# Will this change to a Trainium2 kernel pass its check?

The kernel runs 3 model parts in a row (wan, longf, mobilellm) on the 8 cores of one Trainium2 chip. It is written with Tile and Bass and kept as a source tree under src/, which a build step joins into one file. The check builds it, runs it in the instruction-level simulator with the race detector on, and compares the outputs with a reference. The source before the change passes.

## The change

~~~diff
--- a/src/common/consts.py
+++ b/src/common/consts.py
@@ -5,7 +5,7 @@
 def bufs(stages):
     last = stages[-1]
     return [
-        Buf("tables", (128, 2, 128), F32, stages[0], stages[1]),
+        Buf("tables", (128, 2, 128), F32, stages[0], "w_att"),
         Buf("ident", (128, 128), BF16, stages[0], last),
         Buf("turn", (128, 128), BF16, stages[0], last),
         Buf("half", (128, 128), BF16, stages[0], last),
--- a/src/longf/layer.py
+++ b/src/longf/layer.py
@@ -13,7 +13,8 @@
     x = a["l_x"]
     half = lambda v, t: v[:, :, TILE * t:TILE * t + TILE]
     z = [sublayer.start_sum(ctx, half(x, t), "b_o") for t in range(2)]
-    play((qkv.project(ctx), None), (beside, None))
+    project = qkv.project(ctx)
+    play((project, 1), (beside, 1), (project, 1), (beside, 1), (project, None), (beside, None))
     net.land(ctx.halo_k, nc.tensor)
     mix, x1, hid = ([a.next(n) for _ in range(2)] for n in ("l_mix", "l_x1", "l_hid"))
     look = attention.attend(ctx, mix)
--- a/src/mobilellm/sublayer.py
+++ b/src/mobilellm/sublayer.py
@@ -82,5 +82,5 @@
         cols = slice(WIDTH * c, WIDTH * c + WIDTH)
         nc.vector.tensor_add(y[:, cols], x1[:, cols], got[:, 0, :])
         done(c)
-    yield from share_and_add(ctx, "m_down", "m_part", "m_in_d", 3, product, finish, add)
+    yield from share_and_add(ctx, "m_down", "m_part", "m_in_d", 3, product, finish, add, lag=1)
 
--- a/src/schedule.py
+++ b/src/schedule.py
@@ -26,14 +26,14 @@
     arena = Arena(sbuf, [*ring_bufs(stages, "w_cross"), *consts.bufs(stages), *wan_plan.bufs(), *longf_plan.bufs(stages[0]), *mobilellm_plan.bufs(stages[0])], stages)
     ctx = Ctx(nc, tc, ins, outs, arena, Banks(psum))
     ctx.net, ctx.rank, ctx.tables = Net(tc), nc.partition_id(), Tables(nc)
-    ctx.stream = Stream(tc, arena, wan_plan.loads(ins) + longf_plan.loads(ins) + mobilellm_plan.loads(ins), "w_up.4")
+    ctx.stream = Stream(tc, arena, wan_plan.loads(ins, ctx.rank) + longf_plan.loads(ins) + mobilellm_plan.loads(ins), "w_up.4")
     holds = [nc.dram_tensor(f"y{i}_hold", shape, BF16) for i, shape in enumerate(([1024, 1536], [640, 768]))]
     with tc.manual_schedule():
         ctx.consts = consts.Consts(ctx)
         handed = []
-        wan.run(ctx, lambda c: (longf_qkv.halo_buffers(c), mobilellm.clear_first(c)), lambda: (longf_start.fetches(ctx), mobilellm_start.fetches(ctx)),
+        rest = wan.run(ctx, lambda c: (longf_qkv.halo_buffers(c), mobilellm.clear_first(c)), lambda: (longf_start.fetches(ctx), mobilellm_start.fetches(ctx)),
                 chain(longf.prepare(ctx), mobilellm.prepare(ctx)), lambda: handed.append(longf_handover.send(ctx)))
-        longf.run(ctx, handed[0], wan_output.rows(ctx), lambda: handed.append(mobilellm_handover.send_columns(ctx)))
+        longf.run(ctx, handed[0], chain(rest, wan_output.rows(ctx)), lambda: handed.append(mobilellm_handover.send_columns(ctx)))
         longf_output.rows(ctx)
         rows = mobilellm_handover.send_rows(ctx)
         h = mobilellm_handover.columns(ctx, handed[1])
--- a/src/wan/layer.py
+++ b/src/wan/layer.py
@@ -7,33 +7,34 @@
     clear_first(ctx)
     start.inputs(ctx)
     ctx.stream.ahead(3)
-    start.source_vectors(ctx)
     start.vectors(ctx)
     ctx.stream.ahead(4)
     start.memory_rows(ctx)
-    ctx.stream.ahead(3)
+    start.source_vectors(ctx)
+    ctx.stream.ahead(1)
     start.more_vectors(ctx)
     fetch_more()
     ctx.consts.cast()
     mod.activate(ctx)
+    mod.condition(ctx)
+    part, res = mod.own_part(ctx, ["w_mod_a"]), [a.next("x0h") for _ in range(2)]
     for t in range(2):
         ln1.stats(ctx, t)
-    mod.condition(ctx)
-    part = mod.own_part(ctx)
-    for t in range(2):
-        ln1.normalize(ctx, t)
-        next(part)
-    res = [a.next("x0h") for _ in range(2)]
-    ln1.residual(ctx, 0, res[0])
+    ln1.normalize(ctx, 0)
     drain(part)
-    sent = mod.post(ctx)
+    ln1.normalize(ctx, 1)
     start.products(ctx)
-    start.source_products(ctx)
-    start.rotary(ctx)
-    ln1.residual(ctx, 1, res[1])
-    mod.land(ctx, sent)
+    drain(mod.land(ctx, 0, ctx.nc.tensor))
     ln1.modulate(ctx)
     return res
+def after_keys(ctx, res):
+    start.rotary(ctx)
+    yield
+    for t in range(2):
+        ln1.residual(ctx, t, res[t])
+        yield
+    start.source_products(ctx)
+    yield
 def keys(ctx):
     a, nc, vec = ctx.arena, ctx.nc, ctx.vecs["early"]
     sq, sums = a.next("sq"), []
@@ -72,17 +73,20 @@
     yield from source.project(ctx)
     ctx.source_sent = source.send(ctx)
 def before_out(ctx):
-    mod.biases(ctx)
-    yield
+    yield from mod.own_part(ctx, ["w_mod_b.0", "w_mod_b.1"])
     yield from source.finish(ctx, ctx.source_sent)
     ctx.net.retire("source", ctx.nc.vector)
+    yield from mod.land(ctx, 24, ctx.nc.tensor)
+    mod.biases(ctx)
     yield
 def run(ctx, clear_first, fetch_more, prepare, half_done):
     a, net, nc = ctx.arena, ctx.net, ctx.nc
     ctx.k_in, ctx.v_in, ctx.sums = [a.next("k_in") for _ in range(3)], [a.next("v_in") for _ in range(3)], {}
     res = begin(ctx, clear_first, fetch_more)
-    k, v = keys(ctx), values(ctx)
-    play((k, HEADS + 2), (v, 2), (k, None), (v, None), (queries(ctx), None), (source_positions(ctx), None))
+    k, v, small = keys(ctx), values(ctx), after_keys(ctx, res)
+    play((k, 1), (small, 1), (k, HEADS + 1), (small, 1), (v, 2), (k, None), (v, None), (small, 1), (queries(ctx), None), (small, None))
+    ctx.stream.hold(net, ctx.arrivals[-1])
+    drain(source_positions(ctx))
     ctx.vecs["wan"].turn(TURN)
     proj.query_scale(ctx, "q", ctx.q_sums, a["qstat"], a["qstat_in"], a["rq"])
     pieces = before_out(ctx)
@@ -97,15 +101,16 @@
     play((look, 3))
     for t in ctx.arrivals[3:]:
         net.land(t, nc.tensor)
-    play((look, 4), (pieces, 1), (look, 3), (out[0], 1), (look, 1), (out[0], 1), (look, 1), (out[0], 1), (look, 1), (out[0], 1), (look, 1),
-         (out[0], 1), (look, 1), (out[0], 1), (pieces, 1), (look, None), (out[0], 1), (pieces, 1), (query[0], 1))
+    play((look, 2), (pieces, 1), (look, 1), (pieces, 2), (look, 1), (pieces, 1), (look, 1), (pieces, 1), (look, 1), (pieces, 2), (look, 1), (pieces, 2),
+         (look, 1), (pieces, None), (out[0], 1), (look, 1), (out[0], 1), (look, 1), (out[0], 1), (look, 1), (out[0], 1), (look, 1),
+         (out[0], 1), (look, 1), (out[0], 1), (look, None), (out[0], 1), (query[0], 1))
     for name in ("k_near", "k_far", "k_hop", "v_near", "v_far", "v_hop"):
         net.retire(name, nc.tensor)
     mix2, xb2 = [a.next("mixT") for _ in range(2)], [a.next("x2") for _ in range(2)]
     seek = [cross.attend(ctx, t, cq[t], stat[t], stat_in[t], rc[t], mix2[t]) for t in range(2)]
     out2 = [reduce.attention_out(ctx, t, "w_co", mix2[t], xb2[t], "in_co", res=xb[t], bias_row=2) for t in range(2)]
     norm = [ffn.norm(ctx, t, xb2[t]) for t in range(2)]
-    play((query[0], 1), (pieces, None), (out[1], 1), (query[0], 2), (out[1], 1), (query[0], 1), (out[1], 1), (seek[0], 1), (out[1], 1), (seek[0], 3),
+    play((query[0], 1), (out[1], 1), (query[0], 2), (out[1], 1), (query[0], 1), (out[1], 1), (seek[0], 1), (out[1], 1), (seek[0], 3),
          (out[1], 1), (seek[0], 1), (out[1], 1), (seek[0], 1), (out[1], 1), (query[1], 1), (seek[0], 1), (query[1], 2), (seek[0], None),
          (out2[0], 1), (query[1], 1), (out2[0], 1), (query[1], 1), (out2[0], 1), (seek[1], 1), (out2[0], 1),
          (seek[1], 3), (out2[0], 1), (seek[1], 1), (out2[0], 1), (seek[1], 1), (out2[0], 1), (norm[0], 1), (seek[1], 1), (norm[0], 1),
@@ -115,5 +120,7 @@
     play((up[0], 3), (out2[1], 1), (up[0], 1), (out2[1], 1), (up[0], 1), (out2[1], 1), (norm[1], 1), (up[0], 1), (norm[1], 1),
          (ffn.halve(ctx, 0, xb2[0]), None), (up[0], 1), (norm[1], 1), (up[0], 1), (norm[1], None), (up[0], None), (ffn.halve(ctx, 1, xb2[1]), None), (prepare, 1),
          (up[1], 3), (prepare, 1), (up[1], 3), (prepare, None), (up[1], None))
-    drain(ffn.down(ctx, half_done))
+    down = ffn.down(ctx, half_done)
+    play((down, 6))
+    return down
 
--- a/src/wan/mod.py
+++ b/src/wan/mod.py
@@ -14,37 +14,40 @@
     rows = ctx.arena["cond_rows"]
     ctx.tables.use(SILU)
     ctx.nc.scalar.activation(rows[:], rows[:], ACT.Silu)
-def own_part(ctx):
-    nc, a = ctx.nc, ctx.arena
-    cond, ps = a["condT"], ctx.banks.take((0,), (128, 9), F32)
-    for c in range(3):
-        w = ctx.stream.get(f"w_mod.{c}", shape=(12, 384))
+def own_part(ctx, slots):
+    nc, a, n = ctx.nc, ctx.arena, 3 * len(slots)
+    cond, ps, own, rows = a["condT"], ctx.banks.take((0,), (128, n), F32), a.next("mod_own"), a.next("mod_rows")
+    for c, slot in enumerate(slots):
+        w = ctx.stream.get(slot, shape=(12, 384))
         for j in range(3):
             accumulate(nc, ps[:, 3 * c + j:3 * c + j + 1],
                        [(w[:, k, 128 * j:128 * j + 128], cond[:, k:k + 1]) for k in range(KT)])
-        yield
-    nc.vector.tensor_add(a["mod_own"][:], ps[:], ctx.vecs["b_mod"].col("b_mod", 0, 9))
-    ps = ctx.banks.take((1,), (9, 128), F32)
-    nc.tensor.transpose(ps[:], a["mod_own"][:], ctx.consts.exact[:])
-    nc.vector.tensor_copy(a["mod_rows"][:], ps[:])
     yield
-def post(ctx):
-    dst, src = ctx.arena["mods_rows"], ctx.arena["mod_rows"]
-    return ctx.net.post("mod", lambda r: [Send(q, dst[9 * r:9 * r + 9, :], src[:], 8) for q in range(RANKS)], [dst], [src])
-def land(ctx, t):
-    nc, a = ctx.nc, ctx.arena
-    ctx.net.land(t, nc.tensor)
-    ps = ctx.banks.take((1,), (128, 72), F32)
-    nc.tensor.transpose(ps[:], a["mods_rows"][:], ctx.consts.exact[:72, :72])
-    nc.vector.tensor_copy(a["mods"][:], ps[:])
-    for i in range(2):
-        nc.vector.tensor_scalar(a["mod_plus"][:, i, :], mod(ctx, 3 * i + 1, 0, KT), 1.0, None, op0=ALU.add)
+    nc.vector.tensor_copy(own[:, 0:n], ps[:])
+    yield
+    ps = ctx.banks.take((0,), (n, 128), F32)
+    nc.tensor.transpose(ps[:], own[:, 0:n], ctx.consts.exact[:])
+    yield
+    nc.vector.tensor_copy(rows[0:n], ps[:])
+    dst = a.next("mods_rows")
+    ctx.mod_sent = n, dst, ctx.net.post(f"mod{n}", lambda r: [Send(q, dst[n * r:n * r + n, :], rows[0:n], 8) for q in range(RANKS)], [dst], [rows])
+    yield
+def land(ctx, at, engine):
+    nc, a, (n, rows, t) = ctx.nc, ctx.arena, ctx.mod_sent
+    ctx.net.land(t, engine)
+    ps = ctx.banks.take((0,), (128, RANKS * n), F32)
+    nc.tensor.transpose(ps[:], rows[0:RANKS * n], ctx.consts.exact[:RANKS * n, :RANKS * n])
+    yield
+    nc.vector.tensor_add(a["mods"][:, at:at + RANKS * n], ps[:], ctx.vecs["b_mod"].col("b_mod", at, RANKS * n))
+    i = 0 if at == 0 else 1
+    nc.vector.tensor_scalar(a["mod_plus"][:, i, :], mod(ctx, 3 * i + 1, 0, KT), 1.0, None, op0=ALU.add)
+    ctx.net.retire(f"mod{n}", nc.vector)
+    yield
 def biases(ctx):
     nc, a, vec = ctx.nc, ctx.arena, ctx.vecs["wan"]
     for i, (k, b) in enumerate(((2, "b_o"), (5, "b_down"))):
         nc.vector.scalar_tensor_tensor(a["mod_bias"][:, i, :], mod(ctx, k, 0, KT), 0.5, vec.col(b, 0, KT), op0=ALU.mult, op1=ALU.mult)
     nc.vector.tensor_scalar(a["mod_bias"][:, 2, :], vec.col("b_co", 0, KT), 0.5, None, op0=ALU.mult)
-    ctx.net.retire("mod", nc.vector)
 def mod(ctx, i, k=0, n=1):
     a = 12 * i + k
     return ctx.arena["mods"][:, a:a + n]
--- a/src/wan/plan.py
+++ b/src/wan/plan.py
@@ -1,3 +1,4 @@
+from concourse import bass
 from src.common.arena import Buf
 from src.common.stream import Load, tall
 from src.common.types import BF16, F32
@@ -6,16 +7,16 @@
 def bufs():
     s = "w_start"
     return [
-        Buf("cond_rows", (12, 128), BF16, s, s), Buf("condT", (128, 12), BF16, s, s),
-        Buf("b_vrows", (16, 128), BF16, s, s), Buf("b_vcols", (128, 16), F32, s, s),
+        Buf("cond_rows", (12, 128), BF16, s, s), Buf("condT", (128, 12), BF16, s, "w_att"),
+        Buf("b_vrows", (72, 128), BF16, s, s), Buf("b_vcols", (128, 72), F32, s, "w_att"),
         Buf("e_vrows", (24, 128), BF16, s, "w_mod"), Buf("e_vcols", (128, 24), F32, s, "w_q"),
         Buf("w_vrows", (96, 128), BF16, s, "w_mem"), Buf("w_vcols", (128, 96), F32, s, "w_down"),
         Buf("s_vrows", (8, 128), BF16, s, "w_mod"), Buf("s_vcols", (128, 8), F32, s, "w_mem"),
         Buf("bg", (128, 12), F32, s, "w_q"), Buf("gg", (128, 2), F32, s, "w_mem"), Buf("bg_source", (128, 2), F32, s, "w_mem"),
-        Buf("mod_own", (128, 9), F32, s, "w_mod"), Buf("mod_rows", (9, 128), F32, s, "w_att"),
-        Buf("mods_rows", (72, 128), F32, s, "w_mod"), Buf("mods", (128, 72), F32, s, "w_down"),
+        Buf("mod_own", (128, 6), F32, s, "w_att", copies=2), Buf("mod_rows", (6, 128), F32, s, "w_att", copies=2),
+        Buf("mods_rows", (48, 128), F32, s, "w_att", copies=2), Buf("mods", (128, 72), F32, s, "w_down"),
         Buf("mod_plus", (128, 2, KT), F32, s, "w_up"), Buf("mod_bias", (128, 3, KT), F32, s, "w_down"),
-        Buf("x_rows", (128, 2, 1536), BF16, s, "w_mod"), Buf("n_rows", (128, 2, 1536), BF16, s, "w_mod"),
+        Buf("x_rows", (128, 2, 1536), BF16, s, "w_q"), Buf("n_rows", (128, 2, 1536), BF16, s, "w_mod"),
         Buf("bn", (128, 2, 3, 6), F32, s, s), Buf("mv", (128, 2, 2), F32, s, s),
         Buf("nT", (128, 2, KT, 128), BF16, s, "w_mod"),
         Buf("mem_rows", (128, 2, 1536), BF16, s, "w_mem"), Buf("memT", (128, KT, MEM), BF16, "w_q", "w_mem"),
@@ -23,7 +24,7 @@
         Buf("ck_sq", (128, 2, MEM), BF16, "w_mem", "w_mem"), Buf("ck_sum", (1, MEM), F32, "w_mem", "w_att"), Buf("ck_sums", (8, MEM), F32, s, "w_att"),
         Buf("x0h", (128, KT, 128), BF16, s, "w_cross", copies=2), Buf("x2h", (128, 2, KT, 128), BF16, "w_up", "w_down"),
         Buf("hT", (128, 2, KT, 128), BF16, "w_mod", "w_q"),
-        Buf("cs_rows", (128, 2, 2, 64), BF16, s, "w_mod"), Buf("cs_twice", (128, 2, 2, 128), BF16, s, "w_mod"),
+        Buf("cs_rows", (128, 2, 2, 64), BF16, s, "w_kv"), Buf("cs_twice", (128, 2, 2, 128), BF16, s, "w_kv"),
         Buf("cosT", (128, T), F32, s, "w_q"), Buf("sinT", (128, T), F32, s, "w_q"),
         Buf("xg", (128, 2, T), BF16, "w_kv", "w_q", copies=3), Buf("sq", (128, 6, T), BF16, "w_kv", "w_q"),
         Buf("t1", (128, 2, T), F32, "w_kv", "w_q", copies=2), Buf("t3", (128, 2, T), F32, "w_kv", "w_kv", copies=3),
@@ -53,17 +54,18 @@
         Buf("x3T", (128, KT, T), BF16, "w_down", "l_qkv"), Buf("x3b", (128, 8, 6, 32), BF16, "w_down", "l_att"),
         Buf("y_rows", (128, 2, 1536), BF16, "w_out", "m_out"),
     ]
-def loads(ins):
-    out = []
+def loads(ins, rank):
+    out = [Load("w_mod_a", ((0, 128, (12, 384)), None, tall(ins["wan_w_mod"], bass.ds(rank * 384, 384))))]
     def tall12(w, c, n=384):
         out.append(Load(f"{w}.{c}", ((0, 128, (12, n)), None, tall(ins["wan_" + w], slice(384 * c, 384 * c + n)))))
-    for c in range(3):
-        tall12("w_mod", c)
     for w in ("w_k", "w_v", "w_q"):
         for c in range(2):
             tall12(w, c)
     out.append(Load("w_ckv", ((0, 128, (12, 192)), None, tall(ins["wan_w_ck"], slice(0, 192))),
                     ((12 * 192, 128, (12, 192)), None, tall(ins["wan_w_cv"], slice(0, 192)))))
+    for c in range(2):
+        at = bass.ds(rank * 768 + 3072 + 384 * c, 384)
+        out.append(Load(f"w_mod_b.{c}", ((0, 128, (12, 384)), None, tall(ins["wan_w_mod"], at))))
     for w in ("w_o", "w_cq", "w_co"):
         for c in range(2):
             if w == "w_cq":
--- a/src/wan/specs.py
+++ b/src/wan/specs.py
@@ -1,7 +1,6 @@
 SIDE, GROUP, ALL = "hbm", ("core_a", "core_b"), ("core_a", "core_b", "hbm")
 def specs():
-    out = {"wan_x": (GROUP, None), "wan_cos": (GROUP, None), "wan_sin": (GROUP, None),
-           "wan_w_mod": (None, ALL), "wan_b_mod": (ALL,)}
+    out = {"wan_x": (GROUP, None), "wan_cos": (GROUP, None), "wan_sin": (GROUP, None)}
     for n in ("q", "k", "v", "cq"):
         out[f"wan_w_{n}"], out[f"wan_b_{n}"] = (None, SIDE), (SIDE,)
     out["wan_w_ck"] = out["wan_w_cv"] = (None, ALL)
~~~

## Review

The diff widens b_vrows from 16 to 72 rows and b_vcols from 16 to 72 columns, and reads b_mod at column 24 with 48 columns, yet it shows no change to the code that fills them. Where are the vector tables, the moved source_vectors call, and the mod tiles named across src?

~~~text
$ grep -rnE 'b_mod|_vrows|_vcols|Vectors\(|vecs\[|"mods?_|cs_rows|cs_twice|source_vectors|mod_plus|mod_bias' src
src/wan/reduce.py:7:    nc, bias = ctx.nc, ctx.arena["mod_bias"]
src/wan/cross.py:11:    nc, a, vec = ctx.nc, ctx.arena, ctx.vecs["wan"]
src/wan/cross.py:38:    nc, a, vec = ctx.nc, ctx.arena, ctx.vecs["wan"]
src/wan/layer.py:10:    start.source_vectors(ctx)
src/wan/layer.py:38:    a, nc, vec = ctx.arena, ctx.nc, ctx.vecs["early"]
src/wan/layer.py:61:    a, nc, vec = ctx.arena, ctx.nc, ctx.vecs["early"]
src/wan/layer.py:86:    ctx.vecs["wan"].turn(TURN)
src/wan/start.py:11:    ctx.vecs["b_mod"] = Vectors(ctx, "b_", [("b_mod", ins["wan_b_mod"])], nc.scalar)
src/wan/start.py:13:    ctx.vecs["early"] = Vectors(ctx, "e_", [(n, ctx.ins["wan_" + n]) for n in ("b_q", "b_k", "g_qn", "g_kn")], ctx.nc.scalar)
src/wan/start.py:15:    fetch(ctx, ctx.nc.scalar, "cs", [(a["cs_rows"][:, i], ctx.ins[n].rearrange("(t p) e -> p t e", p=128)) for i, n in enumerate(("wan_cos", "wan_sin"))], [a["cs_rows"]])
src/wan/start.py:16:def source_vectors(ctx):
src/wan/start.py:17:    ctx.vecs["source"] = Vectors(ctx, "s_", [(n, ctx.ins["wan_" + n]) for n in ("b_ck", "g_ckn", "g_cqn")], ctx.nc.scalar)
src/wan/start.py:20:    ctx.vecs["wan"] = Vectors(ctx, "w_", [(n, ctx.ins["wan_" + n]) for n in names], ctx.nc.sync)
src/wan/start.py:22:    v = ctx.vecs["early"]
src/wan/start.py:26:    nc, a, v = ctx.nc, ctx.arena, ctx.vecs["source"]
src/wan/start.py:32:    rows, twice = a["cs_rows"], a["cs_twice"]
src/wan/source.py:9:    nc, a, vec = ctx.nc, ctx.arena, ctx.vecs["source"]
src/wan/plan.py:10:        Buf("b_vrows", (16, 128), BF16, s, s), Buf("b_vcols", (128, 16), F32, s, s),
src/wan/plan.py:11:        Buf("e_vrows", (24, 128), BF16, s, "w_mod"), Buf("e_vcols", (128, 24), F32, s, "w_q"),
src/wan/plan.py:12:        Buf("w_vrows", (96, 128), BF16, s, "w_mem"), Buf("w_vcols", (128, 96), F32, s, "w_down"),
src/wan/plan.py:13:        Buf("s_vrows", (8, 128), BF16, s, "w_mod"), Buf("s_vcols", (128, 8), F32, s, "w_mem"),
src/wan/plan.py:15:        Buf("mod_own", (128, 9), F32, s, "w_mod"), Buf("mod_rows", (9, 128), F32, s, "w_att"),
src/wan/plan.py:16:        Buf("mods_rows", (72, 128), F32, s, "w_mod"), Buf("mods", (128, 72), F32, s, "w_down"),
src/wan/plan.py:17:        Buf("mod_plus", (128, 2, KT), F32, s, "w_up"), Buf("mod_bias", (128, 3, KT), F32, s, "w_down"),
src/wan/plan.py:26:        Buf("cs_rows", (128, 2, 2, 64), BF16, s, "w_mod"), Buf("cs_twice", (128, 2, 2, 128), BF16, s, "w_mod"),
src/wan/mod.py:12:    ctx.vecs["b_mod"].turn(RING)
src/wan/mod.py:26:    nc.vector.tensor_add(a["mod_own"][:], ps[:], ctx.vecs["b_mod"].col("b_mod", 0, 9))
src/wan/mod.py:28:    nc.tensor.transpose(ps[:], a["mod_own"][:], ctx.consts.exact[:])
src/wan/mod.py:29:    nc.vector.tensor_copy(a["mod_rows"][:], ps[:])
src/wan/mod.py:32:    dst, src = ctx.arena["mods_rows"], ctx.arena["mod_rows"]
src/wan/mod.py:38:    nc.tensor.transpose(ps[:], a["mods_rows"][:], ctx.consts.exact[:72, :72])
src/wan/mod.py:41:        nc.vector.tensor_scalar(a["mod_plus"][:, i, :], mod(ctx, 3 * i + 1, 0, KT), 1.0, None, op0=ALU.add)
src/wan/mod.py:43:    nc, a, vec = ctx.nc, ctx.arena, ctx.vecs["wan"]
src/wan/mod.py:45:        nc.vector.scalar_tensor_tensor(a["mod_bias"][:, i, :], mod(ctx, k, 0, KT), 0.5, vec.col(b, 0, KT), op0=ALU.mult, op1=ALU.mult)
src/wan/mod.py:46:    nc.vector.tensor_scalar(a["mod_bias"][:, 2, :], vec.col("b_co", 0, KT), 0.5, None, op0=ALU.mult)
src/wan/attention.py:9:    nc, a, vec = ctx.nc, ctx.arena, ctx.vecs["wan"]
src/wan/ffn.py:33:            nc.vector.tensor_scalar(cen[:, k, :], cen[:, k, :], a["mod_plus"][:, 1, k:k + 1], mod(ctx, 3, k), op0=ALU.mult, op1=ALU.add)
src/wan/ffn.py:36:    nc, vec, hid, h = ctx.nc, ctx.vecs["wan"], ctx.arena["hid"], ctx.arena["h2T"]
src/wan/ffn.py:56:    nc, a, hid, out, bias = ctx.nc, ctx.arena, ctx.arena["hid"], ctx.arena["x3T"], ctx.arena["mod_bias"]
src/wan/specs.py:4:           "wan_w_mod": (None, ALL), "wan_b_mod": (ALL,)}
(54 lines in all)
~~~

The grep showed the tables b_, e_, s_ and cs are loaded in src/wan/start.py lines 11 to 20, and source_products and rotary, which the diff moves from begin into after_keys, start near lines 25 and 31. Which engine loads each table, what turns it, and which bank do these functions use?

~~~text
$ cat -n src/wan/start.py | sed -n '1,60p'
1	from src.common.fetch import fetch
2	from src.common.transpose import rows_to_cols
3	from src.common.vectors import Vectors
4	from src.wan.config import KT
5	RING = (4, 5, 6, 7)
6	def inputs(ctx):
7	    nc, a, ins = ctx.nc, ctx.arena, ctx.ins
8	    fetch(ctx, nc.sync, "cond", [(a["cond_rows"][:], ins["wan_cond"].rearrange("o (t p) -> (o t) p", p=128))], [a["cond_rows"]])
9	    x = a["x_rows"]
10	    fetch(ctx, nc.scalar, "x", [(x[:, t, :], ins["wan_x"][128 * t:128 * t + 128, :]) for t in range(2)], [x])
11	    ctx.vecs["b_mod"] = Vectors(ctx, "b_", [("b_mod", ins["wan_b_mod"])], nc.scalar)
12	def vectors(ctx):
13	    ctx.vecs["early"] = Vectors(ctx, "e_", [(n, ctx.ins["wan_" + n]) for n in ("b_q", "b_k", "g_qn", "g_kn")], ctx.nc.scalar)
14	    a = ctx.arena
15	    fetch(ctx, ctx.nc.scalar, "cs", [(a["cs_rows"][:, i], ctx.ins[n].rearrange("(t p) e -> p t e", p=128)) for i, n in enumerate(("wan_cos", "wan_sin"))], [a["cs_rows"]])
16	def source_vectors(ctx):
17	    ctx.vecs["source"] = Vectors(ctx, "s_", [(n, ctx.ins["wan_" + n]) for n in ("b_ck", "g_ckn", "g_cqn")], ctx.nc.scalar)
18	def more_vectors(ctx):
19	    names = ["b_cq", "b_v", "b_cv", "b_o", "b_co", "b_down", "b_up"]
20	    ctx.vecs["wan"] = Vectors(ctx, "w_", [(n, ctx.ins["wan_" + n]) for n in names], ctx.nc.sync)
21	def products(ctx):
22	    v = ctx.vecs["early"]
23	    v.turn(RING)
24	    ctx.nc.vector.tensor_mul(ctx.arena["bg"][:, 0:12], v.col("b_q", 0, 12), v.col("g_qn", 0, 12))
25	def source_products(ctx):
26	    nc, a, v = ctx.nc, ctx.arena, ctx.vecs["source"]
27	    v.turn(RING)
28	    nc.vector.tensor_mul(a["gg"][:], v.col("g_ckn", 0, 2), v.col("g_cqn", 0, 2))
29	    nc.vector.tensor_mul(a["bg_source"][:], v.col("b_ck", 0, 2), a["gg"][:])
30	def rotary(ctx):
31	    nc, a = ctx.nc, ctx.arena
32	    rows, twice = a["cs_rows"], a["cs_twice"]
33	    for i in range(2):
34	        dup = twice[:, i].rearrange("p t (e two) -> p t e two", two=2)
35	        nc.gpsimd.tensor_copy(dup, rows[:, i].unsqueeze(3).broadcast_to([128, 2, 64, 2]))
36	    for i in range(2):
37	        out = a[("cosT", "sinT")[i]]
38	        for t in range(2):
39	            rows_to_cols(ctx, RING, twice[:, i, t, :], 1, lambda k0, n, ps: nc.vector.tensor_copy(out[:, 128 * t:128 * t + 128], ps[:, 0, :]))
40	def memory_rows(ctx):
41	    rows = ctx.arena["mem_rows"]
42	    fetch(ctx, ctx.nc.sync, "mem", [(rows[:], ctx.ins["wan_mem"].rearrange("(t p) d -> p t d", p=128))], [rows])
43	def memory(ctx):
44	    nc, a = ctx.nc, ctx.arena
45	    for t in range(2):
46	        cols = a["memT"][:, :, 128 * t:128 * t + 128]
47	        rows_to_cols(ctx, RING, a["mem_rows"][:, t], KT, lambda k0, n, ps: nc.scalar.copy(cols[:, k0:k0 + n, :], ps[:, :, :]), 6)
48	        yield
~~~

Lines 25 to 29 showed source_products turns the s_ table and so reads s_vrows, whose life in plan.py ends at w_mod, a span the diff leaves alone. The hazard is that its bytes are given to a later tile first. How does the arena place tiles, and does it guard one access against a neighbour's reuse?

~~~text
$ cat -n src/common/arena.py | sed -n '1,75p'
1	from dataclasses import dataclass
2	from concourse import bass, mybir
3	BANK = 2048
4	LIMIT = 212_800
5	@dataclass(frozen=True)
6	class Buf:
7	    name: str
8	    shape: tuple
9	    dtype: object
10	    first: str
11	    last: str
12	    copies: int = 1
13	    @property
14	    def slot_bytes(self):
15	        n = 1
16	        for d in self.shape[1:]:
17	            n *= d
18	        return -(-n * mybir.dt.size(self.dtype) // 32) * 32
19	    @property
20	    def bytes(self):
21	        return self.slot_bytes * self.copies
22	def place(bufs, stages):
23	    at = {s: i for i, s in enumerate(stages)}
24	    span = {b.name: (at[b.first], at[b.last]) for b in bufs}
25	    long = lambda b: 1 + span[b.name][1] - span[b.name][0]
26	    for key in (lambda b: -b.bytes * long(b), lambda b: -b.bytes * long(b) ** 2, lambda b: -b.bytes * long(b) ** 0.5,
27	                lambda b: (-long(b), -b.bytes), lambda b: -b.bytes, lambda b: (span[b.name][0], -b.bytes)):
28	        placed, lost = _lowest(sorted(bufs, key=key), span)
29	        if not lost:
30	            return placed
31	    raise AssertionError(f"SBUF plan: no room for {lost}")
32	def _lowest(bufs, span):
33	    placed = {}
34	    for b in bufs:
35	        lo, hi = span[b.name]
36	        assert lo <= hi, b.name
37	        taken = sorted((placed[o.name], placed[o.name] + o.bytes) for o in bufs
38	                       if o.name in placed and span[o.name][0] <= hi and lo <= span[o.name][1])
39	        off = 0
40	        for a, z in taken:
41	            if off + b.bytes <= a:
42	                break
43	            off = max(off, z)
44	        if off + b.bytes > LIMIT:
45	            return placed, b.name
46	        placed[b.name] = off
47	    return placed, None
48	class Arena:
49	    def __init__(self, pool, bufs, stages):
50	        self.pool, self.bufs = pool, {b.name: b for b in bufs}
51	        assert len(self.bufs) == len(bufs), "two buffers of one name"
52	        self.offsets, self.made, self.turn = place(bufs, stages), {}, {}
53	    def __getitem__(self, name):
54	        if name not in self.made:
55	            self.made[name] = self.next(name)
56	        return self.made[name]
57	    def next(self, name):
58	        b = self.bufs[name]
59	        turn = self.turn[name] = self.turn.get(name, -1) + 1
60	        off = self.offsets[name] + b.slot_bytes * (turn % b.copies)
61	        return self.pool.tile(list(b.shape), b.dtype, name=f"{name}_{turn}", offset=off)
62	class Banks:
63	    def __init__(self, pool):
64	        self.pool, self.turn, self.count = pool, {}, 0
65	    def take(self, ring, shape, dtype):
66	        turn = self.turn[ring] = self.turn.get(ring, -1) + 1
67	        self.count += 1
68	        bank = ring[turn % len(ring)]
69	        return self.pool.tile(list(shape), dtype, name=f"ps{self.count}", offset=bank * BANK)
~~~

In arena.py, place lets tiles share bytes once their stage spans do not meet, and next takes a pool tile at a fixed offset without any stage check. So an s_vrows read after w_mod may meet a w_kv tile. When does Vectors take, fill, read and turn its rows tile, and which engines serve?

~~~text
$ cat -n src/common/vectors.py | sed -n '1,45p'
1	from src.common.fetch import fetch
2	from src.common.types import BF16
3	class Vectors:
4	    def __init__(self, ctx, prefix, vectors, engine):
5	        self.ctx, self.rows, self.cols, self.at, self.n = ctx, ctx.arena[prefix + "vrows"], ctx.arena[prefix + "vcols"], {}, 0
6	        pairs = []
7	        for name, v in vectors:
8	            size = v.shape[0]
9	            full, rest = divmod(size, 128)
10	            a = self.at[name] = self.n
11	            if full:
12	                pairs.append((self.rows[a:a + full, :], v[0:full * 128].rearrange("(t p) -> t p", p=128)))
13	            if rest:
14	                pairs.append((self.rows[a + full:a + full + 1, 0:rest], v[full * 128:size].rearrange("(t p) -> t p", t=1)))
15	            self.n += full + bool(rest)
16	        assert self.n <= 128, (prefix, self.n)
17	        ctx.nc.vector.memset(self.rows[:], 0.0)
18	        fetch(ctx, engine, prefix + "vec", pairs, [self.rows])
19	    def turn(self, ring):
20	        nc, n = self.ctx.nc, self.n
21	        ps = self.ctx.banks.take(ring, (128, 128), BF16)
22	        nc.tensor.transpose(ps[:, :n], self.rows[:n, :], self.ctx.consts.ident[:n, :n])
23	        nc.vector.tensor_copy(self.cols[:, :n], ps[:, :n])
24	    def col(self, name, i=0, n=1):
25	        a = self.at[name] + i
26	        return self.cols[:, a:a + n]
27	def wide(cols, n):
28	    return cols.unsqueeze(2).broadcast_to([cols.shape[0], cols.shape[1], n])
~~~

The diff puts source_products in after_keys, whose last step is played after queries in src/wan/layer.py. In which order are the tiles of keys, values and queries taken, and what do they write before that read?

~~~text
$ cat -n src/wan/layer.py | sed -n '1,80p'
1	from src.common.order import drain, play
2	from src.wan import attention, cross, ffn, ln1, mod, proj, reduce, source, start
3	from src.wan.config import HEADS, T
4	from src.wan.proj import TURN
5	def begin(ctx, clear_first, fetch_more):
6	    a = ctx.arena
7	    clear_first(ctx)
8	    start.inputs(ctx)
9	    ctx.stream.ahead(3)
10	    start.source_vectors(ctx)
11	    start.vectors(ctx)
12	    ctx.stream.ahead(4)
13	    start.memory_rows(ctx)
14	    ctx.stream.ahead(3)
15	    start.more_vectors(ctx)
16	    fetch_more()
17	    ctx.consts.cast()
18	    mod.activate(ctx)
19	    for t in range(2):
20	        ln1.stats(ctx, t)
21	    mod.condition(ctx)
22	    part = mod.own_part(ctx)
23	    for t in range(2):
24	        ln1.normalize(ctx, t)
25	        next(part)
26	    res = [a.next("x0h") for _ in range(2)]
27	    ln1.residual(ctx, 0, res[0])
28	    drain(part)
29	    sent = mod.post(ctx)
30	    start.products(ctx)
31	    start.source_products(ctx)
32	    start.rotary(ctx)
33	    ln1.residual(ctx, 1, res[1])
34	    mod.land(ctx, sent)
35	    ln1.modulate(ctx)
36	    return res
37	def keys(ctx):
38	    a, nc, vec = ctx.arena, ctx.nc, ctx.vecs["early"]
39	    sq, sums = a.next("sq"), []
40	    def done(j, xg):
41	        t3 = a.next("t3")
42	        proj.rope(ctx, xg, lambda t1, t2: nc.vector.tensor_add(t3[:], t1[:], t2[:]))
43	        sums.append(t3)
44	    yield from proj.heads(ctx, "w_k", lambda k: a["hT"][:, :, k, :], lambda i: vec.col("g_kn", i), lambda i: a["bg"][:, 6 + i:7 + i],
45	                          lambda i: vec.col("b_k", i), sq, done)
46	    t = proj.post_key_sums(ctx, "kstat", sq, "kstat", "kstat_in")
47	    yield
48	    rk = a.next("rk")
49	    proj.key_scale(ctx, "kstat", t, "kstat", "kstat_in", rk)
50	    wide = rk[:].unsqueeze(1).broadcast_to([128, 2, T])
51	    for j in range(3):
52	        nc.vector.tensor_mul(a["k_own"][:, 2 * j:2 * j + 2, :], sums[j][:], wide)
53	    ctx.k_sent = ctx.net.gather("k", *ctx.k_in, a["k_own"])
54	    yield
55	def values(ctx):
56	    a = ctx.arena
57	    yield from proj.values(ctx, "w_v", lambda t, k: a["hT"][:, t, k, :], a["v_own"])
58	    ctx.v_sent = ctx.net.gather("v", *ctx.v_in, a["v_own"])
59	    yield
60	def queries(ctx):
61	    a, nc, vec = ctx.arena, ctx.nc, ctx.vecs["early"]
62	    sq = a.next("sq")
63	    def done(j, xg):
64	        proj.rope(ctx, xg, lambda t1, t2: nc.vector.tensor_add(a["qT"][:, 2 * j:2 * j + 2, :], t1[:], t2[:]))
65	    yield from proj.heads(ctx, "w_q", lambda k: a["hT"][:, :, k, :], lambda i: vec.col("g_qn", i), lambda i: a["bg"][:, i:i + 1],
66	                          lambda i: vec.col("b_q", i), sq, done)
67	    ctx.q_sums = proj.row_sums(ctx, TURN, "q", sq, a["qstat"], a["qstat_in"], [slice(0, 128), slice(128, 256)])
68	    ctx.arrivals = [*ctx.net.forward(ctx.k_sent), *ctx.net.forward(ctx.v_sent)]
69	    yield
70	def source_positions(ctx):
71	    yield from start.memory(ctx)
72	    yield from source.project(ctx)
73	    ctx.source_sent = source.send(ctx)
74	def before_out(ctx):
75	    mod.biases(ctx)
76	    yield
77	    yield from source.finish(ctx, ctx.source_sent)
78	    ctx.net.retire("source", ctx.nc.vector)
79	    yield
80	def run(ctx, clear_first, fetch_more, prepare, half_done):
~~~

Vectors takes rows at its making and turn reads them by TensorE at lines 19 to 23; layer.py showed keys and values take sq, t3, rk, k_own and v_own, and the diff runs source_products after queries. The hazard is that the s_vrows bytes are reused by then. Which spans and sizes share its place?

~~~text
$ cat -n src/wan/plan.py | sed -n '1,57p'
1	from src.common.arena import Buf
2	from src.common.stream import Load, tall
3	from src.common.types import BF16, F32
4	from src.wan.config import FF_OWN, KT, MEM, T, UP_TILES
5	STAGES = ["w_start", "w_mod", "w_kv", "w_q", "w_mem", "w_att", "w_cross", "w_ln2", "w_up", "w_down", "w_out"]
6	def bufs():
7	    s = "w_start"
8	    return [
9	        Buf("cond_rows", (12, 128), BF16, s, s), Buf("condT", (128, 12), BF16, s, s),
10	        Buf("b_vrows", (16, 128), BF16, s, s), Buf("b_vcols", (128, 16), F32, s, s),
11	        Buf("e_vrows", (24, 128), BF16, s, "w_mod"), Buf("e_vcols", (128, 24), F32, s, "w_q"),
12	        Buf("w_vrows", (96, 128), BF16, s, "w_mem"), Buf("w_vcols", (128, 96), F32, s, "w_down"),
13	        Buf("s_vrows", (8, 128), BF16, s, "w_mod"), Buf("s_vcols", (128, 8), F32, s, "w_mem"),
14	        Buf("bg", (128, 12), F32, s, "w_q"), Buf("gg", (128, 2), F32, s, "w_mem"), Buf("bg_source", (128, 2), F32, s, "w_mem"),
15	        Buf("mod_own", (128, 9), F32, s, "w_mod"), Buf("mod_rows", (9, 128), F32, s, "w_att"),
16	        Buf("mods_rows", (72, 128), F32, s, "w_mod"), Buf("mods", (128, 72), F32, s, "w_down"),
17	        Buf("mod_plus", (128, 2, KT), F32, s, "w_up"), Buf("mod_bias", (128, 3, KT), F32, s, "w_down"),
18	        Buf("x_rows", (128, 2, 1536), BF16, s, "w_mod"), Buf("n_rows", (128, 2, 1536), BF16, s, "w_mod"),
19	        Buf("bn", (128, 2, 3, 6), F32, s, s), Buf("mv", (128, 2, 2), F32, s, s),
20	        Buf("nT", (128, 2, KT, 128), BF16, s, "w_mod"),
21	        Buf("mem_rows", (128, 2, 1536), BF16, s, "w_mem"), Buf("memT", (128, KT, MEM), BF16, "w_q", "w_mem"),
22	        Buf("ck_part", (128, 2, MEM), BF16, "w_mem", "w_att"), Buf("cv_part", (128, 2, 192), BF16, "w_mem", "w_att"),
23	        Buf("ck_sq", (128, 2, MEM), BF16, "w_mem", "w_mem"), Buf("ck_sum", (1, MEM), F32, "w_mem", "w_att"), Buf("ck_sums", (8, MEM), F32, s, "w_att"),
24	        Buf("x0h", (128, KT, 128), BF16, s, "w_cross", copies=2), Buf("x2h", (128, 2, KT, 128), BF16, "w_up", "w_down"),
25	        Buf("hT", (128, 2, KT, 128), BF16, "w_mod", "w_q"),
26	        Buf("cs_rows", (128, 2, 2, 64), BF16, s, "w_mod"), Buf("cs_twice", (128, 2, 2, 128), BF16, s, "w_mod"),
27	        Buf("cosT", (128, T), F32, s, "w_q"), Buf("sinT", (128, T), F32, s, "w_q"),
28	        Buf("xg", (128, 2, T), BF16, "w_kv", "w_q", copies=3), Buf("sq", (128, 6, T), BF16, "w_kv", "w_q"),
29	        Buf("t1", (128, 2, T), F32, "w_kv", "w_q", copies=2), Buf("t3", (128, 2, T), F32, "w_kv", "w_kv", copies=3),
30	        Buf("kstat", (128, T), F32, "w_kv", "w_q"), Buf("kstat_in", (128, T), F32, s, "w_kv"),
31	        Buf("rk", (128, T), F32, "w_kv", "w_att", copies=2),
32	        Buf("qstat", (128, 2), F32, s, "w_down"), Buf("qstat_in", (128, 2), F32, s, "w_down"), Buf("rq", (128, 2), F32, s, "w_down"),
33	        Buf("ck", (128, 6, MEM), BF16, s, "w_ln2"), Buf("cv", (128, 2, 768), BF16, s, "w_ln2"),
34	        Buf("k_own", (128, 6, T), BF16, "w_kv", "w_att"), Buf("k_in", (128, 6, T), BF16, s, "w_att", copies=3),
35	        Buf("v_own", (128, 2, 768), BF16, "w_kv", "w_att"), Buf("v_in", (128, 2, 768), BF16, s, "w_att", copies=3),
36	        Buf("qT", (128, 6, T), BF16, "w_q", "w_att"),
37	        Buf("p", (128, 1024), BF16, "w_att", "w_ln2", copies=3),
38	        Buf("pT", (128, 8, 128), BF16, "w_att", "w_ln2", copies=2),
39	        Buf("st", (128, 8), F32, s, "w_down", copies=6),
40	        Buf("mixT", (128, 6, 128), BF16, "w_att", "w_up", copies=2),
41	        Buf("x1", (128, KT, 128), BF16, "w_att", "w_ln2", copies=2), Buf("x2", (128, KT, 128), BF16, "w_cross", "w_up", copies=2),
42	        Buf("part", (128, 4, 128), BF16, "w_att", "w_down", copies=6),
43	        Buf("in_o", (128, 4, 128), BF16, "w_q", "w_cross", copies=6),
44	        Buf("in_co", (128, 4, 128), BF16, "w_att", "w_up", copies=6),
45	        Buf("in_down", (128, 4, 128), BF16, "w_ln2", "w_down", copies=6),
46	        Buf("cqT", (128, 6, 128), BF16, "w_att", "w_ln2", copies=2), Buf("csq", (128, 6, 128), BF16, "w_att", "w_cross", copies=1),
47	        Buf("cstat", (128, 1), F32, s, "w_down", copies=2), Buf("cstat_in", (128, 1), F32, s, "w_down", copies=2),
48	        Buf("rc", (128, 1), F32, s, "w_down", copies=2),
49	        Buf("mean", (128, 128), F32, "w_ln2", "w_up", copies=2), Buf("rstd", (128, 128), F32, "w_ln2", "w_up", copies=2),
50	        Buf("sq2", (128, KT, 128), BF16, "w_ln2", "w_up"),
51	        Buf("h2T", (128, 2, KT, 128), BF16, "w_ln2", "w_up"),
52	        Buf("hid", (128, UP_TILES, T), BF16, "w_up", "w_down"),
53	        Buf("x3T", (128, KT, T), BF16, "w_down", "l_qkv"), Buf("x3b", (128, 8, 6, 32), BF16, "w_down", "l_att"),
54	        Buf("y_rows", (128, 2, 1536), BF16, "w_out", "m_out"),
55	    ]
56	def loads(ins):
57	    out = []
~~~

Plan lines 13, 34 and 35 show s_vrows ends at w_mod while k_own and v_own begin at w_kv, so their bytes may coincide; lines 28 to 31 add xg, sq, t1, t3, kstat and rk. How does the tile pool treat an offset tile laid over one still read later: wait, refusal or stale read?

~~~text
$ grep -rnE 'overlap|deadlock|released|last use|last_use|offset=|manual_schedule|cycle of' docs
(library or docs, not printed)
~~~

The grep pointed to docs/trainium-docs/programming-models/02-tile.md lines 48 to 69: offset tiles may overlap, and the first write of a tile waits on the users of tiles written earlier there. What does that page say of a late reader of the earlier tile: stale read, refusal, or wait?

~~~text
$ cat -n docs/trainium-docs/programming-models/02-tile.md | sed -n '44,70p'
(library or docs, not printed)
~~~

By line 48, the first write of an offset tile is held back while a tile written before it on those bytes still has a use to come; lines 62 and 63 name two particular cases that stop the compile as a deadlock. Whether s_vrows shares bytes depends on offsets, and the schedule.py hunk shows ring_bufs and consts among the arena's tiles, on a line the change leaves alone. What sizes and spans does ring_bufs have?

~~~text
$ grep -rnE 'Buf\(|ring|SLOT|[Ss]tages|bytes|def |next\(|WEIGHT|retire' src/common/stream.py
3:SLOT = 4608
4:SLOTS, MORE = 10, 3
5:def ring_bufs(stages, more_from):
6:    return [Buf("ring", (128, SLOT), BF16, stages[0], stages[-1], copies=SLOTS), Buf("ring_more", (128, SLOT), BF16, more_from, stages[-1], copies=MORE)]
8:    def __init__(self, name, *parts):
10:    def issue(self, tc, slot, sem):
16:    def __init__(self, tc, arena, loads, grow_at):
19:        self.sems = [tc.alloc_semaphore(f"ring{i}") for i in range(SLOTS + MORE)]
24:            joined = at >= 0 and at % (SLOTS + MORE) < MORE
25:            self.order.append(SLOTS + at % (SLOTS + MORE) if joined else turn % SLOTS)
27:    def ahead(self, n=1):
30:            slot = self.arena.next("ring" if place < SLOTS else "ring_more")
34:    def hold(self, net, t):
39:    def get(self, name, off=0, parts=128, shape=None):
43:def view(slot, off, parts, shape):
47:    assert off + n <= SLOT, (off, shape)
50:def tall(src, cols):
~~~

Stream lines 3 to 6 give a ring of 10 slots of 4608 BF16 columns alive from the first stage to the last, so 92160 bytes are barred to s_vrows throughout. Which tiles of consts, longf and mobilellm also begin before w_kv, or between w_kv and w_att, with which sizes?

~~~text
$ grep -rnE 'Buf\(.*(stages\[|first|start,|early|, "w_att"\))|Buf\("([lm]_|halo)[^)]*\), *[A-Z0-9]+, *(s|a|z|f|first|start|begin|early|stage|at|"w_[a-z0-9]+"),' src
src/wan/plan.py:15:        Buf("mod_own", (128, 9), F32, s, "w_mod"), Buf("mod_rows", (9, 128), F32, s, "w_att"),
src/wan/plan.py:22:        Buf("ck_part", (128, 2, MEM), BF16, "w_mem", "w_att"), Buf("cv_part", (128, 2, 192), BF16, "w_mem", "w_att"),
src/wan/plan.py:23:        Buf("ck_sq", (128, 2, MEM), BF16, "w_mem", "w_mem"), Buf("ck_sum", (1, MEM), F32, "w_mem", "w_att"), Buf("ck_sums", (8, MEM), F32, s, "w_att"),
src/wan/plan.py:34:        Buf("k_own", (128, 6, T), BF16, "w_kv", "w_att"), Buf("k_in", (128, 6, T), BF16, s, "w_att", copies=3),
src/wan/plan.py:35:        Buf("v_own", (128, 2, 768), BF16, "w_kv", "w_att"), Buf("v_in", (128, 2, 768), BF16, s, "w_att", copies=3),
src/wan/plan.py:36:        Buf("qT", (128, 6, T), BF16, "w_q", "w_att"),
src/mobilellm/plan.py:8:        Buf("m_vrows", (18, 128), BF16, start, "w_up"), Buf("m_vcols", (128, 18), F32, "w_up", "m_norm"),
src/mobilellm/plan.py:9:        Buf("m_edge", (128, 3), F32, start, "w_up"), Buf("m_mask", (128, KEYS), BF16, "w_up", "m_att"),
src/mobilellm/plan.py:10:        Buf("m_cs", (128, 2, 32), BF16, start, "m_qkv"),
src/mobilellm/plan.py:12:        Buf("m_in", (128, 4, 6, 32), BF16, "w_kv", "m_in"), Buf("m_rows", (128, SEEN), BF16, "w_kv", "m_o"),
src/mobilellm/plan.py:17:        Buf("m_q", (128, HEADS, T), BF16, "w_up", "m_att"),
src/mobilellm/plan.py:18:        Buf("m_kv", (128, KV_WIDTH), BF16, "w_up", "m_att"), Buf("m_kv_in", (128, KV_WIDTH), BF16, start, "m_att", copies=3),
src/mobilellm/plan.py:20:        Buf("m_st", (128, 4), F32, start, "m_out", copies=6),
src/mobilellm/plan.py:25:        Buf("m_ss", (128, 5), F32, start, "m_out"),
src/common/stream.py:6:    return [Buf("ring", (128, SLOT), BF16, stages[0], stages[-1], copies=SLOTS), Buf("ring_more", (128, SLOT), BF16, more_from, stages[-1], copies=MORE)]
src/common/consts.py:8:        Buf("tables", (128, 2, 128), F32, stages[0], stages[1]),
src/common/consts.py:9:        Buf("ident", (128, 128), BF16, stages[0], last),
src/common/consts.py:10:        Buf("turn", (128, 128), BF16, stages[0], last),
src/common/consts.py:11:        Buf("half", (128, 128), BF16, stages[0], last),
src/common/consts.py:12:        Buf("ones", (128, 128), BF16, stages[0], last),
src/common/consts.py:13:        Buf("exact_ones", (8, 128), F32, stages[0], last),
src/common/consts.py:14:        Buf("values", (128, 16), F32, stages[0], last),
src/longf/plan.py:8:        Buf("l_vrows", (64, 128), BF16, start, "w_up"), Buf("l_vcols", (128, 64), F32, "w_up", "l_out"),
src/longf/plan.py:9:        Buf("l_edge", (128, 2), F32, start, "w_up"), Buf("l_mask", (TILE, 2, WINDOW), BF16, "w_up", "l_att"),
src/longf/plan.py:10:        Buf("l_in", (128, 5, KT, 32), BF16, "w_kv", "l_in"), Buf("l_x", (128, KT, T), BF16, "l_in", "l_o"),
src/longf/plan.py:11:        Buf("l_q", (128, HEADS, T), BF16, "w_up", "l_att"),
src/longf/plan.py:13:        Buf("l_k_in", (128, 3, T), BF16, start, "l_att", copies=2), Buf("l_v_in", (TILE, 2, 384), BF16, start, "l_att", copies=2),
src/longf/plan.py:15:        Buf("l_st", (TILE, 4), F32, start, "l_out", copies=6),
src/longf/plan.py:18:        Buf("l_in_o", (128, KT, TILE), BF16, "w_down", "l_o", copies=2), Buf("l_in_d", (128, KT, TILE), BF16, "l_att", "l_down", copies=2),
~~~

Those lines show m_in, m_rows and l_in begin at w_kv and several longf and mobilellm tiles at the start. To work the placement, weight being bytes times stages, and so decide what lies over s_vrows, which stage lists, constants and other longf and mobilellm tiles stand in src?

~~~text
$ grep -rnE 'Buf\("[lm]_|^[A-Z_0-9, ]*(SEEN|KV_WIDTH|KT|MEM|KEYS|WINDOW|TILE|STAGES|UP_TILES)[A-Z_0-9, ]* = ' src
src/wan/config.py:2:D, T, MEM = 1536, 256, 256
src/wan/config.py:3:KT = D // 128
src/wan/config.py:7:UP_TILES = 18
src/wan/config.py:10:KEYS = 1024
src/wan/plan.py:5:STAGES = ["w_start", "w_mod", "w_kv", "w_q", "w_mem", "w_att", "w_cross", "w_ln2", "w_up", "w_down", "w_out"]
src/mobilellm/handover.py:7:FROM, TILE, FIRST = 160, 80, 128
src/mobilellm/config.py:2:KT = D // 128
src/mobilellm/config.py:3:SEEN = 768
src/mobilellm/config.py:5:FF_TILES = 12
src/mobilellm/config.py:8:KEYS = 512
src/mobilellm/config.py:10:KV_WIDTH = 2 * T + KV * HD
src/mobilellm/plan.py:5:STAGES = ["m_in", "m_qkv", "m_att", "m_o", "m_norm", "m_ff", "m_down", "m_out"]
src/mobilellm/plan.py:8:        Buf("m_vrows", (18, 128), BF16, start, "w_up"), Buf("m_vcols", (128, 18), F32, "w_up", "m_norm"),
src/mobilellm/plan.py:9:        Buf("m_edge", (128, 3), F32, start, "w_up"), Buf("m_mask", (128, KEYS), BF16, "w_up", "m_att"),
src/mobilellm/plan.py:10:        Buf("m_cs", (128, 2, 32), BF16, start, "m_qkv"),
src/mobilellm/plan.py:11:        Buf("l_yb", (128, 5, 6, 32), BF16, "l_down", "m_att"),
src/mobilellm/plan.py:12:        Buf("m_in", (128, 4, 6, 32), BF16, "w_kv", "m_in"), Buf("m_rows", (128, SEEN), BF16, "w_kv", "m_o"),
src/mobilellm/plan.py:13:        Buf("m_sq", (128, 4, 6, 32), BF16, "m_in", "m_in"), Buf("m_rstd", (128, T), F32, "m_in", "m_in"),
src/mobilellm/plan.py:14:        Buf("m_u", (128, 6, T), BF16, "m_in", "m_in"), Buf("m_hT", (128, KT, T), BF16, "m_in", "m_ff"),
src/mobilellm/plan.py:15:        Buf("m_t1", (128, 12, 64), F32, "m_qkv", "m_qkv"), Buf("m_t2", (128, 12, 64), F32, "m_qkv", "m_qkv"),
src/mobilellm/plan.py:16:        Buf("m_qk", (128, 12, 64), BF16, "m_qkv", "m_qkv"),
src/mobilellm/plan.py:17:        Buf("m_q", (128, HEADS, T), BF16, "w_up", "m_att"),
src/mobilellm/plan.py:18:        Buf("m_kv", (128, KV_WIDTH), BF16, "w_up", "m_att"), Buf("m_kv_in", (128, KV_WIDTH), BF16, start, "m_att", copies=3),
src/mobilellm/plan.py:19:        Buf("m_p", (128, KEYS), BF16, "m_att", "m_att", copies=3), Buf("m_pT", (128, 4, 3, T), BF16, "m_att", "m_att", copies=2),
src/mobilellm/plan.py:20:        Buf("m_st", (128, 4), F32, start, "m_out", copies=6),
src/mobilellm/plan.py:21:        Buf("m_mix", (128, 5, T), BF16, "m_att", "m_o"),
src/mobilellm/plan.py:22:        Buf("m_part", (128, 1, 384), BF16, "m_o", "m_down", copies=3),
src/mobilellm/plan.py:23:        Buf("m_in_o", (128, 1, 384), BF16, "l_down", "m_o", copies=3), Buf("m_in_d", (128, 1, 384), BF16, "m_o", "m_down", copies=3),
src/mobilellm/plan.py:24:        Buf("m_x1", (128, D), F32, "m_o", "m_out"), Buf("m_n", (128, D), BF16, "m_o", "m_norm"),
src/mobilellm/plan.py:25:        Buf("m_ss", (128, 5), F32, start, "m_out"),
src/mobilellm/plan.py:26:        Buf("m_gate", (128, 4, T), BF16, "m_ff", "m_ff", copies=2), Buf("m_hid", (128, FF_TILES, T), BF16, "m_ff", "m_down"),
src/mobilellm/plan.py:27:        Buf("m_y", (128, D), BF16, "m_down", "m_out"), Buf("m_hold", (128, 4, 384), BF16, "m_qkv", "m_out", copies=3),
src/longf/config.py:1:D, T, TILE = 768, 160, 80
src/longf/config.py:2:KT = D // 128
src/longf/config.py:5:FF_TILES = 12
src/longf/config.py:9:WINDOW = 5 * TILE
src/longf/plan.py:5:STAGES = ["l_in", "l_qkv", "l_att", "l_o", "l_up", "l_down", "l_out"]
src/longf/plan.py:8:        Buf("l_vrows", (64, 128), BF16, start, "w_up"), Buf("l_vcols", (128, 64), F32, "w_up", "l_out"),
src/longf/plan.py:9:        Buf("l_edge", (128, 2), F32, start, "w_up"), Buf("l_mask", (TILE, 2, WINDOW), BF16, "w_up", "l_att"),
src/longf/plan.py:10:        Buf("l_in", (128, 5, KT, 32), BF16, "w_kv", "l_in"), Buf("l_x", (128, KT, T), BF16, "l_in", "l_o"),
(53 lines in all)
~~~

Plan spans give k_in and v_in 92160 to 110592, mem_rows to 116736, x0h from 119808 above ring_more; k_own (3072) fills 116736 to 119808, where s_vrows (256), ending at w_mod, also lands after e_vrows. Does proj.heads, called by queries, tie TensorE and VectorE so that k_own's wait closes a circle?

~~~text
$ cat -n src/wan/proj.py | sed -n '1,60p'
1	from src.common.matmul import accumulate, parts
2	from src.common.norms import column_sums, rsqrt
3	from src.common.types import ACT, ALU, F32
4	from src.wan.config import D, EPS, HEADS, KT, SCALE, T
5	ACC, TURN = (0, 1, 2, 3), (4, 5, 6, 7)
6	def heads(ctx, weight, src, gain, bias_gain, bias, sq, done):
7	    nc, late = ctx.nc, None
8	    for i in range(HEADS):
9	        w = ctx.stream.get(f"{weight}.{i // 3}", shape=(12, 384))
10	        at = 128 * (i % 3)
11	        ps = ctx.banks.take(ACC, (128, T), F32)
12	        pieces = len(src(0).shape) - 1
13	        accumulate(nc, ps[:] if pieces == 1 else parts(ps[:], 2), [(w[:, k, at:at + 128], src(k)) for k in range(KT)])
14	        if i % 2 == 0:
15	            xg = ctx.arena.next("xg")
16	        nc.scalar.activation(xg[:, i % 2, :], ps[:], ACT.Identity, bias=bias_gain(i), scale=gain(i))
17	        nc.scalar.activation(sq[:, i, :], ps[:], ACT.Square, bias=bias(i))
18	        if late is not None:
19	            done(*late)
20	        late = (i // 2, xg) if i % 2 else None
21	        yield
22	    done(*late)
23	    yield
24	def rope(ctx, xg, emit):
25	    nc, a = ctx.nc, ctx.arena
26	    cos, sin = (a[n][:].unsqueeze(1).broadcast_to([128, 2, T]) for n in ("cosT", "sinT"))
27	    t1, t2 = a.next("t1"), a.next("t1")
28	    nc.vector.tensor_mul(t1[:], xg[:], cos)
29	    ps = ctx.banks.take(TURN, (128, 2, T), F32)
30	    for j in range(2):
31	        nc.tensor.matmul(ps[:, j, :], ctx.consts.turn[:], xg[:, j, :], start=True, stop=True)
32	    nc.vector.tensor_mul(t2[:], ps[:], sin)
33	    emit(t1, t2)
34	def post_key_sums(ctx, name, sq, stat, stat_in):
35	    nc, a = ctx.nc, ctx.arena
36	    ps = ctx.banks.take(ACC, (128, T), F32)
37	    column_sums(ctx, ps[:], [sq[:, i, :] for i in range(HEADS)])
38	    nc.scalar.copy(a[stat][:], ps[:])
39	    return ctx.net.swap(name, a[stat_in], a[stat])
40	def key_scale(ctx, name, t, stat, stat_in, out):
41	    nc, a = ctx.nc, ctx.arena
42	    ctx.net.land(t, nc.vector)
43	    nc.vector.tensor_add(out[:], a[stat][:], a[stat_in][:])
44	    ctx.net.retire(name, nc.vector)
45	    rsqrt(ctx, out[:], out[:], D, EPS)
46	def row_sums(ctx, ring, name, sq, stat, stat_in, tokens):
47	    nc = ctx.nc
48	    ps = ctx.banks.take(ring, (128, len(tokens)), F32)
49	    for j, tok in enumerate(tokens):
50	        accumulate(nc, ps[:, j:j + 1], [(sq[:, i, tok], ctx.consts.ones[:, 0:1]) for i in range(HEADS)])
51	    nc.vector.tensor_copy(stat[:], ps[:])
52	    return ctx.net.swap(name, stat_in, stat)
53	def query_scale(ctx, name, t, stat, stat_in, out):
54	    nc = ctx.nc
55	    ctx.net.land(t, nc.vector)
56	    nc.vector.tensor_add(out[:], stat[:], stat_in[:])
57	    ctx.net.retire(name, nc.vector)
58	    rsqrt(ctx, out[:], out[:], D, EPS, factor=SCALE)
59	def values(ctx, weight, src, out):
60	    nc = ctx.nc
~~~

Yes: proj.py lines 28 to 32 give each query rope a TURN bank read by VectorE, and lines 46 to 51 give a fourth, so the fifth take, for s_vrows, needs VectorE past k_own. The ln1, Net and stream bodies were not read. Does the check end in that circle?

## Verdict

1. The change moves source_products from begin, before keys, to the last step of after_keys, played after queries. s_vrows still ends at w_mod (plan.py:13).
2. Before, Vectors.turn (vectors.py:19-23) read s_vrows before k_own was written.
3. Placement, worked from the read spans: ring to 92160; k_in and v_in to 110592; mem_rows to 116736; x0h from 119808. ring_more starts only at w_cross. k_own, 3072 bytes, likely fills 116736 to 119808. e_vrows and s_vrows, 256 bytes each and free of k_own's stages, take that lowest gap too: s_vrows at 116992 to 117248.
4. The Tile page says k_own's first write waits for the last use of s_vrows. That write is VectorE's tensor_mul (layer.py:52); the last use is TensorE's transpose (vectors.py:22), now after queries.
5. That transpose takes a bank of 4 to 7. Three query ropes (proj.py:28-32) and row_sums (proj.py:46-51) take four before it, so its bank is the first query rope's, freed by a VectorE multiply (line 32) that stands behind k_own. VectorE and TensorE wait on each other.
6. cs_rows and x_rows were lengthened with their moves, and condT and b_vcols to w_att. The mod semaphores, stream order, ln1 and the lag=1 change were not read and stay open. The circle in steps 3 to 5 weighs most: deadlock.

Forecast: deadlock.

## The check

~~~text
tile_stack_wan_longf_mobilellm.py: 52 modules, 1930 lines
E   concourse.bass_interp.DeadlockException: Deadlock detected!
E   Tile k_own_0_2064 (needed by I-2065, InstTensorTensor from src/wan/layer.py:53) is waiting for a slot of tag 'offset=116736 bytes=3072 bufs=1 align_bytes=32' of pool 'arena' (bufs=1); live tiles on the bytes of that tag's free slots: s_vrows_0_216.
E   Tile ps43_4083 (needed by I-4084, InstMatmult from src/common/vectors.py:22) is waiting for a slot of tag 'offset=12288 bytes=2048 bufs=1 align_bytes=32' of pool 'banks' (bufs=1); all of that tag's slots are held by ps36_3211.
E   If the tiles on a line above must be live at the same time, raise bufs= for their tag or give some of them another tag.
E   If tiles on the same bytes must be live at the same time, give one of them other bytes, for example with offset= or a larger ring window.
Core 0 deadlocked waiting for tile slot k_own_0_2064 (space=SB, bytes=393216, tag=Some("offset=116736 bytes=3072 bufs=1 align_bytes=32_arena_95")) in I-2065
Core 0 deadlocked waiting for tile slot ps43_4083 (space=PSUM, bytes=262144, tag=Some("offset=12288 bytes=2048 bufs=1 align_bytes=32_banks_98")) in I-4084
(cores stuck: [0]; every core's waits and its program are in check.log)
1 failed
~~~

## Finding the cause

Yes, the build ended in the circle: k_own at offset 116736 waits for s_vrows, and ps43 waits for a bank held by ps36. The remedy is the span of s_vrows in src/wan/plan.py, line 13 as listed above and line 14 of the changed file. Does the kernel build and pass once s_vrows keeps its bytes through w_q?

The message names k_own, written at src/wan/layer.py line 53 of the changed file, waiting for the bytes of s_vrows, and ps43, the bank for the transpose at src/common/vectors.py line 22, waiting for ps36. The change plays source_products after queries, but src/wan/plan.py still ends s_vrows at w_mod, and the arena lays it inside k_own, which begins at w_kv. VectorE cannot write k_own before TensorE transposes s_vrows. That transpose needs the fifth bank taken from 4 to 7 since the first query rope, and by proj.py lines 28 to 32 that rope's bank, likely ps36, is freed by a VectorE multiply standing behind the k_own write. The moved source_products line set it off, because the span of s_vrows was not lengthened as those of cs_rows and x_rows were.

~~~diff
--- a/src/wan/plan.py
+++ b/src/wan/plan.py
@@ -11,7 +11,7 @@
         Buf("b_vrows", (72, 128), BF16, s, s), Buf("b_vcols", (128, 72), F32, s, "w_att"),
         Buf("e_vrows", (24, 128), BF16, s, "w_mod"), Buf("e_vcols", (128, 24), F32, s, "w_q"),
         Buf("w_vrows", (96, 128), BF16, s, "w_mem"), Buf("w_vcols", (128, 96), F32, s, "w_down"),
-        Buf("s_vrows", (8, 128), BF16, s, "w_mod"), Buf("s_vcols", (128, 8), F32, s, "w_mem"),
+        Buf("s_vrows", (8, 128), BF16, s, "w_q"), Buf("s_vcols", (128, 8), F32, s, "w_mem"),
         Buf("bg", (128, 12), F32, s, "w_q"), Buf("gg", (128, 2), F32, s, "w_mem"), Buf("bg_source", (128, 2), F32, s, "w_mem"),
         Buf("mod_own", (128, 6), F32, s, "w_att", copies=2), Buf("mod_rows", (6, 128), F32, s, "w_att", copies=2),
         Buf("mods_rows", (48, 128), F32, s, "w_att", copies=2), Buf("mods", (128, 72), F32, s, "w_down"),
~~~

The arena keeps s_vrows apart from k_own and from the other tiles that begin at w_kv or w_q, so the k_own write no longer waits for the late transpose. The build likely finds room and the check likely passes, though the mod exchange and stream bodies were not read.

~~~text
tile_stack_wan_longf_mobilellm.py: 52 modules, 1930 lines
Relative error of output 0 in the simulator: 4.532e-03
Relative error of output 1 in the simulator: 7.582e-03
Relative error of output 2 in the simulator: 7.756e-03
1 passed
~~~

## Why

The change plays source_products after queries, so TensorE transposes s_vrows there (src/common/vectors.py line 22), while src/wan/plan.py still ended s_vrows at w_mod and the arena laid it on bytes of k_own, which begins at w_kv. The build deadlocked: k_own's write (src/wan/layer.py line 53) waited at offset 116736 for s_vrows, and the transpose's bank, ps43, waited for ps36. By the order of bank takes in src/wan/proj.py, ps36 is the first query rope's, read by a VectorE multiply written after k_own's; the output does not name that reader. With s_vrows lengthened to w_q, the one edit, the check passed.

In these runs, s_vrows ending at w_mod held while its turn preceded keys and failed once its turn followed queries; with the later turn, a span through w_q held.

Read before the verdict: src/wan/start.py:1-60, src/common/arena.py:1-75, src/common/vectors.py:1-45, src/wan/layer.py:1-80, src/wan/plan.py:1-57, docs/trainium-docs/programming-models/02-tile.md:44-70, src/wan/proj.py:1-60.
